# Will this change to a Trainium2 kernel pass its check?

The kernel runs 3 model parts in a row (gemma1b, dsv2, olmo1) on the 8 cores of one Trainium2 chip. It is written with Tile and Bass and kept as a source tree under src/, which a build step joins into one file. The check builds it, runs it in the instruction-level simulator with the race detector on, and compares the outputs with a reference. The source before the change passes.

## The change

~~~diff
--- a/src/common/arena.py
+++ b/src/common/arena.py
@@ -5,6 +5,7 @@
 class Arena:
     def __init__(self, nc):
         self.nc, self.tensors, self.tiny_at = nc, {}, ZONES["CONST"][0]
+        self.at = {}
         self.used = set()
         nc.alloc_sbuf_tensor("arena", [128, sum(size for _, size in ZONES.values()) // 2], mybir.dt.bfloat16)
     def put(self, name, shape, dtype, zone, at):
@@ -13,6 +14,7 @@
             size *= n
         start, room = ZONES[zone]
         assert at % 32 == 0 and at + size <= room, (name, zone, at, size, room)
+        self.at[name] = at
         self.tensors[name] = self.nc.alloc_sbuf_tensor_at(name, list(shape), dtype, offset=BASE + start + at)
         return self.tensors[name]
     def tiny(self, name, shape, dtype):
--- a/src/common/stream.py
+++ b/src/common/stream.py
@@ -1,8 +1,6 @@
 from src.common.lanes import Mark
 def tiles(dram, k0, k1, p=128):
     return dram[p * k0 : p * k1, :].rearrange("(k p) c -> p k c", p=p)
-def columns(total, each):
-    return [slice(c, min(c + each, total)) for c in range(0, total, each)]
 class Stream:
     def __init__(self, k, depth=16):
         self.k, self.depth, self.count = k, depth, 0
--- a/src/dsv2/inputs.py
+++ b/src/dsv2/inputs.py
@@ -1,8 +1,8 @@
 import concourse.bass as bass
 from src.common.consts import Batch
 from src.common.kit import BF
-from src.common.stream import columns, tiles
-from src.dsv2.config import D, FF, HIDDEN, PAD
+from src.common.stream import tiles
+from src.dsv2.config import FF, HIDDEN, PAD
 def load_small(k):
     batch = Batch(k, k.pool, "dsv2_small")
     for name in ("cos", "sin"):
@@ -15,18 +15,16 @@
 def load_tiles(k, name, k0, k1, after=()):
     out = {"w_q": "d_wq_raw", "w_lift": "d_lift", "w_o": "d_wo"}[name]
     k.m.setdefault(("loaded", out), []).append(k.stream.load(k.sb[out][:, k0:k1, :], tiles(k.ins[f"dsv2_{name}"], k0, k1), after))
-def load_up(k, name, c, after):
-    out, c = k.sb[f"d_{name}"][:, 0 : FF * 16].rearrange("p (k c) -> p k c", c=FF), columns(FF, FF // 2)[c]
-    for k0 in (0, 8):
-        src = tiles(k.ins[f"dsv2_w_{name}"], k0, k0 + 8)[:, :, c]
-        k.m.setdefault(f"d_{name}", []).append(k.stream.load(out[:, k0 : k0 + 8, c], src, after))
+def load_up(k, name, k0, k1, after):
+    out = k.sb[f"d_{name}"][:, FF * k0 : FF * k1].rearrange("p (k c) -> p k c", c=FF)
+    k.m.setdefault(f"d_{name}", []).append(k.stream.load(out, tiles(k.ins[f"dsv2_w_{name}"], k0, k1), after))
 def pad(k, after):
     k.pool.wait(after)
     for name in ("d_gate", "d_up"):
         k.m["d_pad"] = k.pool.done(k.nc.gpsimd.memset(k.sb[name][:, 16 * FF : 16 * FF + PAD], 0.0))
 def load_down(k, after):
     down, n = k.ins["dsv2_w_down"], HIDDEN[-1][1]
-    for c in columns(D, 256):
-        k.m.setdefault("d_down", []).append(k.stream.load(k.sb["d_down"][:, 0:5, c], tiles(down, 0, 5)[:, :, c], after))
+    for j in range(5):
+        k.m.setdefault("d_down", []).append(k.stream.load(k.sb["d_down"][:, j : j + 1, :], tiles(down, j, j + 1), after))
     k.m["d_down"].append(k.stream.load(k.sb["d_down"][0:n, 5, :], down[640:684, :], after))
 
--- a/src/dsv2/out.py
+++ b/src/dsv2/out.py
@@ -31,7 +31,7 @@
         t = mm(k, k.banks.acc(bank, 128, 1), sb["x2_sq"][:, m, _cols(g)], sb["ones"][:, 0:1], m == 0, m == 1, mark=m == 1)
     k.dve.wait(t)
     a = k.banks.free[bank] = copy(k.dve, sb["xg_src"].bitcast(F32)[:, g, 128:129], k.banks.acc(bank, 128, 1))
-    before = [k.m["y0b", 2], k.m["y0_rows", 2].read if g else None]
+    before = [k.m["y0b", 2], k.m["y0_rows", 2].read] if g else []
     k.m["xg", g] = k.exchange.gather(sb[f"xg{g}"].bitcast(I32)[:], sb["xg_src"].bitcast(I32)[:, g, :], "R p c -> S p R c", after=[a, k.m["xg_src", g], *before])
 def token_scales(k, g, bank):
     sb = k.sb
--- a/src/dsv2/plan.py
+++ b/src/dsv2/plan.py
@@ -12,7 +12,7 @@
     at = row("D", at, ("qn", [128, 2, 256], BF), ("q_raw", [128, 256], BF), ("q_rot", [128, 256], BF), ("d_t1", [128, 128], F32),
         ("d_t2", [128, 128], F32), ("d_cosT", [128, 256], BF), ("d_sinT", [128, 256], BF), ("d_mix_src", [128, 2, 128], BF),
         ("k_rot", [128, 256], BF), ("kn", [128, 2, 256], BF), ("fold", [128, 384], F32))
-    assert at <= 60096
+    assert k.sb.at["fold"] == 58304 and at <= 60096
     row("D", 60096, ("x2", [128, 2, 256], F32))
     row("D", 0, ("lat_sq0", [128, 4, 128], BF), ("lat_r0", [128, 128], F32), ("d_prob0", [128, 2, 128], F32), ("d_probn0", [128, 2, 128], BF),
         ("d_probT0", [128, 2, 128], BF), ("d_v", [128, 2, 256], BF), ("d_mix0", [128, 8, 2, 128], BF))
@@ -24,6 +24,7 @@
     row("D", 0, ("r2", [128, 256], F32), ("d_a", [128, 6, 128], BF))
     row("D", 3584, ("y1_tok", [128, 2, 256], BF), *((f"d_hid{g}", [128, 6, n], BF) for g, (_, n) in enumerate(GROUPS)), ("y1b", [128, 2, 256], BF))
     row("D", 8704, *((f"d_y_src{g}", [128, 8, 2, n], BF) for g, (_, n) in enumerate(GROUPS)))
-    row("D", 32768, *((f"d_y_dst{g}", [128, 8, 2, n], BF) for g, (_, n) in enumerate(GROUPS)))
+    for g, place_ in enumerate((58560, 43712, 32768)):
+        row("D", place_, (f"d_y_dst{g}", [128, 8, 2, GROUPS[g][1]], BF))
     row("B", 24576, ("y1_all0", [128, 8, 256], BF), ("y1_all1", [128, 8, 256], BF))
 
--- a/src/gemma1b/inputs.py
+++ b/src/gemma1b/inputs.py
@@ -1,7 +1,7 @@
 import numpy as np
 import concourse.bass as bass
 from src.common.consts import NEVER, Batch, inline
-from src.common.stream import columns, tiles
+from src.common.stream import tiles
 from src.gemma1b.config import FF, GROUPS, HIDDEN, KT, PAD, WINDOW
 def masks():
     out = []
@@ -25,9 +25,8 @@
     k.m.setdefault(name, []).append(k.stream.load(out, tiles(k.ins[f"gemma1b_{name}"], k0, k1), after))
 def load_down(k, k0, k1, after=()):
     down, n, full = k.ins["gemma1b_w_down"], HIDDEN[-1][1], min(k1, 6)
-    for c in columns(1152, 288):
-        if k0 < full:
-            k.m.setdefault("w_down", []).append(k.stream.load(k.sb["w_down"][:, k0:full, c], tiles(down, k0, full)[:, :, c], after))
+    if k0 < full:
+        k.m.setdefault("w_down", []).append(k.stream.load(k.sb["w_down"][:, k0:full, :], tiles(down, k0, full), after))
     if k1 == 7:
         k.m.setdefault("w_down", []).append(k.stream.load(k.sb["w_down"][0:n, 6, :], down[768:864, :], after))
 def pad(k):
--- a/src/olmo1/attend.py
+++ b/src/olmo1/attend.py
@@ -49,7 +49,7 @@
     sb, out = k.sb, k.banks.acc(bank, 128, PAIRS)
     k.pe.wait(k.m["o_pT"], k.m["o_v"], k.banks.free[bank] if first == 0 else None)
     for pair in range(first, last):
-        v = sb["o_v0"][:, pair, :] if pair < 64 else sb["o_v1"][:, pair - 64, :]
+        v = sb["o_v0"][:, pair, :] if pair < 64 else sb[f"o_v{pair // 16 - 3}"][:, pair % 16, :]
         t = mm(k, out[:, pair : pair + 1], v, sb["o_pT"][:, pair : pair + 1], True, True, mark=pair == last - 1)
     if last == PAIRS:
         k.dve.wait(k.m["o_new v"], t)
--- a/src/olmo1/inputs.py
+++ b/src/olmo1/inputs.py
@@ -8,7 +8,7 @@
     k.m.setdefault(("o_w", i), []).append(k.stream.load(out, tiles(k.ins[f"olmo1_w_{name}"], k0, k1), after))
 def load_values(k, part, after):
     h, b = divmod(CHUNK * part, 48)
-    out = k.sb["o_v0"][:, CHUNK * part : CHUNK * part + CHUNK, :] if part < 4 else k.sb["o_v1"][:, CHUNK * (part - 4) : CHUNK * (part - 3), :]
+    out = k.sb["o_v0"][:, CHUNK * part : CHUNK * part + CHUNK, :] if part < 4 else k.sb[f"o_v{part - 3}"][:]
     k.m.setdefault("o_v", []).append(k.stream.load(out, k.ins["olmo1_v_past"][b : b + CHUNK, h, :, :].rearrange("b s e -> s b e"), after))
 def load_wo(k, after):
     k.m["o_wo"] = k.stream.load(k.sb["o_wo"][:], tiles(k.ins["olmo1_w_o"], 0, 16), after)
--- a/src/olmo1/plan.py
+++ b/src/olmo1/plan.py
@@ -7,7 +7,9 @@
     at = row("C", 0, ("o_v0", [128, 64, 128], BF), ("y1T", [128, 8, 2, 48], BF), ("o_c", [128, 16, 48], BF), ("o_sq", [128, 16, 48], BF),
              ("o_mix", [128, 8, 2, 48], BF))
     assert at <= 22656
-    row("D", 43712, ("o_v1", [128, 32, 128], BF), ("o_wo", [128, 16, 256], BF))
+    row("D", 36864, ("o_v1", [128, 16, 128], BF))
+    at = row("D", 46272, ("o_v2", [128, 16, 128], BF), ("o_wo", [128, 16, 256], BF))
+    assert at == 58560
     at = row("D", 40960, ("o_e", [96, 128], F32), ("o_p", [96, 128], BF), ("o_pT", [128, 96], BF), ("o_qk", [128, 4, 48], BF),
              ("o_vT", [128, 96], F32), ("o_q", [128, 96], BF), ("o_qxk", [128, 96], F32))
     assert at <= 43712
--- a/src/schedule.py
+++ b/src/schedule.py
@@ -76,114 +76,108 @@
     consts.turn_gains(k, 6)
     fold.turn_tables(k, 7)
     d_inputs.load_kv(k, [k.m["mix"], k.m["kr", "q", 1], k.m["xo"]])
-    for k0 in (0, 8):
-        d_inputs.load_tiles(k, "w_q", k0, k0 + 8)
+    d_inputs.load_tiles(k, "w_q", 0, 4)
     out.w_o(k, 0)
     for g in range(3):
         out.residual(k, g, (1, 6, 7)[g], 0)
     act_tables.use(k, "gelu")
 def stream_for_dsv2(k):
     done = [k.m["x1", 2], k.m["y_attn"]]
-    inputs.load_down(k, 2, 7, k.m["hT", 0])
+    d_inputs.load_tiles(k, "w_q", 4, 10, k.m["hT", 0])
+    inputs.load_down(k, 2, 7)
+    d_inputs.load_tiles(k, "w_q", 10, 16)
     d_inputs.load_tiles(k, "w_lift", 0, 4)
     d_inputs.load_tiles(k, "w_o", 0, 16)
     d_inputs.pad(k, done)
-    for half in (0, 1):
-        for name in ("gate", "up"):
-            d_inputs.load_up(k, name, half, done)
+    for name in ("gate", "up"):
+        for k0 in (0, 4, 8, 12):
+            d_inputs.load_up(k, name, k0, k0 + 4, done)
 UP = ((0, 2), (1, 3))
 def gemma1b_down(k, g, banks=(0, 1, 2)):
     for c in range(3):
         mlp.down_part(k, g, c, banks[c], c == 1)
 def gemma1b_mlp(k):
     up = lambda g, j: mlp.up_tile(k, g, j, UP[j % 2])
+    late = lambda j: mlp.late_tile(k, 2, j, UP[j % 2])
     for j in range(7):
         up(0, j)
         for i in {1: (0, 1), 2: (2, 3), 3: (4, 5), 4: (6, 7), 5: (8,)}.get(j, ()):
             fold.fold_tile(k, "wkv", i)
-    fold.fold_tile(k, "wq", 0)
+    for j in range(7):
+        up(1, j)
+        if j > 1:
+            fold.fold_tile(k, "wq", 2 * j - 4), fold.fold_tile(k, "wq", min(2 * j - 3, 8))
     gemma1b_down(k, 0, (4, 5, 6))
-    for j in range(3):
-        up(1, j)
-        fold.fold_tile(k, "wq", 2 * j + 1), fold.fold_tile(k, "wq", 2 * j + 2)
-    act_tables.use(k, "exp")
-    up(1, 3)
+    act_tables.use(k, "exp")
+    gemma1b_down(k, 1, (7, 4, 5))
+    fold.fold_lift(k)
+    late(0), late(1)
     finish.start(k, 0, 7)
-    up(1, 4)
+    late(2)
     finish.end(k, 0, 4)
-    up(1, 5)
+    late(3)
     finish.send(k, 0, 5)
+    late(4)
+    finish.start(k, 1, 6)
+    late(5)
+    finish.end(k, 1, 7)
+    late(6)
+    finish.send(k, 1, 4)
     act_tables.use(k, "gelu")
-    up(1, 6)
-    fold.fold_tile(k, "wq", 7), fold.fold_tile(k, "wq", 8)
-    act_tables.use(k, "exp")
-    gemma1b_down(k, 1)
-    fold.fold_lift(k)
+    mlp.late_act(k, 2)
+    act_tables.use(k, "exp")
+    gemma1b_down(k, 2)
 def queries(k, g, banks):
     for part, bank in zip((2, 0, 1), banks):
         project.query_tile(k, g, part, bank)
     project.rotate_queries(k, g, banks[0])
+def lift_half(k, g, banks):
+    a, b, c, d = banks
+    lift.latent_squares(k, g)
+    lift.keys(k, g, 0, a)
+    lift.keys(k, g, 1, b)
+    lift.latent_scales(k, g, c)
+    lift.values(k, g, d)
+    lift.scale_keys(k, g, 0, a)
+    lift.scale_keys(k, g, 1, b)
 def dsv2_attention(k):
-    late = lambda j: mlp.late_tile(k, 2, j, UP[j % 2])
     project.latents(k, 0, 4)
+    project.rotate_keys(k, 0, 3)
     queries(k, 0, (5, 6, 7))
-    project.rotate_keys(k, 0, 4)
-    late(0)
-    finish.start(k, 1, 4)
-    lift.latent_squares(k, 0)
-    late(1)
-    finish.end(k, 1, 5)
-    lift.keys(k, 0, 0, 6)
-    lift.keys(k, 0, 1, 7)
-    lift.latent_scales(k, 0, 4)
-    finish.send(k, 1, 5)
-    lift.values(k, 0, 5)
-    lift.scale_keys(k, 0, 0, 6)
-    lift.scale_keys(k, 0, 1, 7)
-    late(2)
+    finish.rows(k, 0, (0, 1))
+    project.latents(k, 1, 4)
+    project.rotate_keys(k, 1, 3)
+    queries(k, 1, (5, 6, 7))
+    finish.rows(k, 1, (0, 1))
+    lift_half(k, 0, (4, 5, 2, 3))
     d_attend.scores(k, 0, 0, 6)
     d_attend.scores(k, 0, 1, 7)
-    late(3), late(4)
-    d_attend.turn_probs(k, 0, 0, 4)
-    d_attend.turn_probs(k, 0, 1, 5)
+    lift_half(k, 1, (4, 5, 0, 1))
+    d_attend.turn_probs(k, 0, 0, 2)
+    d_attend.turn_probs(k, 0, 1, 3)
     d_attend.mix(k, 0, 0, 6)
     d_attend.mix(k, 0, 1, 7)
-    late(5)
-    project.latents(k, 1, 4)
-    queries(k, 1, (5, 6, 7))
-    project.rotate_keys(k, 1, 4)
-    late(6)
-    act_tables.use(k, "gelu")
-    mlp.late_act(k, 2)
-    act_tables.use(k, "exp")
-    lift.latent_squares(k, 1)
-    gemma1b_down(k, 2)
-    lift.keys(k, 1, 0, 6)
-    lift.keys(k, 1, 1, 7)
-    lift.latent_scales(k, 1, 4)
-    lift.values(k, 1, 5)
-    lift.scale_keys(k, 1, 0, 6)
-    lift.scale_keys(k, 1, 1, 7)
-    d_out.w_o(k, 0, 4)
-    d_attend.scores(k, 1, 0, 6)
-    d_attend.scores(k, 1, 1, 7)
-    finish.rows(k, 0, (0, 1))
-    finish.start(k, 2, 2)
-    finish.rows(k, 1, (0, 1))
-    finish.end(k, 2, 3)
-    d_out.residual(k, 0, 4)
-    d_attend.turn_probs(k, 1, 0, 5)
-    d_out.send(k, 0, 0)
-    d_attend.turn_probs(k, 1, 1, 4)
+    d_attend.scores(k, 1, 0, 4)
+    d_attend.scores(k, 1, 1, 5)
+    finish.start(k, 2, 0)
+    finish.end(k, 2, 1)
+    d_attend.turn_probs(k, 1, 0, 2)
+    d_attend.turn_probs(k, 1, 1, 3)
     d_attend.mix(k, 1, 0, 6)
     d_attend.mix(k, 1, 1, 7)
-    finish.rows(k, 2, (2, 3))
+    finish.rows(k, 2, (0, 1))
+    d_out.w_o(k, 0, 4)
+    d_out.residual(k, 0, 4)
+    d_out.send(k, 0, 0)
+    d_out.w_o(k, 1, 5)
+    d_out.residual(k, 1, 5)
+    d_out.send(k, 1, 1)
     o_project.prepare(k)
 def stream_for_olmo1(k):
-    d_inputs.load_down(k, k.m["folded"])
+    d_inputs.load_down(k, [k.m["folded"], k.m["kvT", 1]])
     k.m["kT free"] = k.m["up done", 2]
     for c in (0, 1):
-        o_inputs.load_keys(k, c, [k.m["query", 1, 1], k.m["down", 2]])
+        o_inputs.load_keys(k, c, [k.m["xg", 0], k.m["down", 2]])
     for i in range(3):
         for k0 in (0, 8):
             o_inputs.load_projection(k, i, k0, k0 + 8, ())
@@ -198,13 +192,9 @@
         for n in quads:
             d_mlp.down(k, g, n // 2, n % 2, banks[n], n % 2 == 1)
     d_out.token_scales(k, 0, 5)
-    up(0, 0), up(0, 1), up(0, 2)
-    d_out.w_o(k, 1, 4)
-    d_out.residual(k, 1, 4)
-    up(0, 3), up(0, 4)
-    d_out.send(k, 1, 5)
-    up(0, 5)
     act_tables.use(k, "silu")
+    for j in range(6):
+        up(0, j)
     d_mlp.act(k, 0)
     up(1, 0)
     down(0, 0, 1, 2, 3, banks=(4, 5, 6, 7))
~~~

## Review

The change moves stream order, tile placements in zone D and the order of the engines; nothing has been printed yet. This look opens the schedule before the change: which loads, waits and phase order surround the lines that the change edits?

~~~text
$ cat -n src/schedule.py | sed -n '1,80p'
1	from src.common import act_tables, consts
2	from src.common.warm import warm
3	from src.dsv2 import attend as d_attend
4	from src.dsv2 import fold, lift, project, rows
5	from src.dsv2 import inputs as d_inputs
6	from src.dsv2 import mlp as d_mlp
7	from src.dsv2 import out as d_out
8	from src.gemma1b import attend, finish, inputs, mlp, out, qkv, tables, turn_x
9	from src.olmo1 import attend as o_attend
10	from src.olmo1 import inputs as o_inputs
11	from src.olmo1 import keys as o_keys
12	from src.olmo1 import out as o_out
13	from src.olmo1 import project as o_project
14	def gemma1b_attention(k):
15	    k.read_core_index()
16	    consts.load_first(k)
17	    inputs.load_x(k)
18	    inputs.load_small(k)
19	    act_tables.use(k, "exp")
20	    inputs.load_qkv(k, "w_k")
21	    inputs.load_tables(k)
22	    inputs.load_qkv(k, "w_q")
23	    inputs.load_qkv(k, "w_v")
24	    inputs.load_out(k)
25	    for k0 in (0, 3, 6):
26	        inputs.load_up(k, "w_gate", k0, k0 + 3)
27	    inputs.pad(k)
28	    k.exchange.prime()
29	    consts.load_second(k)
30	    d_inputs.load_small(k)
31	    warm(k, 12, 7)
32	    consts.first_gain(k)
33	    turn_x.turn_tile(k, 0)
34	    turn_x.turn_tile(k, 1)
35	    for kt in range(2, 9):
36	        turn_x.turn_tile(k, kt)
37	        qkv.keys(k, kt - 2)
38	        if kt in (3, 5):
39	            turn_x.token_squares(k, (3, 5).index(kt))
40	    turn_x.token_squares(k, 2)
41	    qkv.keys(k, 7)
42	    qkv.keys(k, 8)
43	    turn_x.token_scales(k)
44	    tables.spread_gains(k, 1)
45	    tables.build(k, "k", 1)
46	    qkv.project(k, "q", 0)
47	    qkv.rotate(k, "k", 0, 0)
48	    qkv.project(k, "q", 1)
49	    qkv.rotate(k, "k", 1, 1)
50	    qkv.turn_rotated(k, "k", 0, 0)
51	    tables.build(k, "q", 1)
52	    qkv.project(k, "v", 0)
53	    qkv.rotate(k, "k", 2, 0)
54	    qkv.turn_rotated(k, "k", 1, 1)
55	    qkv.rotate(k, "q", 0, 1)
56	    qkv.values(k, 0)
57	    qkv.project(k, "v", 1)
58	    inputs.load_up(k, "w_up", 0, 3, k.pe.last)
59	    inputs.load_up(k, "w_up", 3, 6)
60	    qkv.turn_rotated(k, "k", 2, 0)
61	    qkv.rotate(k, "q", 1, 0)
62	    qkv.turn_rotated(k, "q", 0, 1)
63	    attend.scores(k, 0, 2)
64	    qkv.values(k, 1)
65	    qkv.project(k, "v", 2)
66	    inputs.load_up(k, "w_up", 6, 9, k.pe.last)
67	    qkv.turn_rotated(k, "q", 1, 0)
68	    attend.scores(k, 1, 3)
69	    qkv.values(k, 2)
70	    turn_x.own_x(k, 6)
71	    inputs.load_down(k, 0, 2, k.pe.last)
72	    attend.turn_probs(k, 0, 4)
73	    attend.turn_probs(k, 1, 5)
74	    attend.mix(k, 7)
75	def gemma1b_out(k):
76	    consts.turn_gains(k, 6)
77	    fold.turn_tables(k, 7)
78	    d_inputs.load_kv(k, [k.m["mix"], k.m["kr", "q", 1], k.m["xo"]])
79	    for k0 in (0, 8):
80	        d_inputs.load_tiles(k, "w_q", k0, k0 + 8)
~~~

The first 80 lines of src/schedule.py end inside gemma1b_out, so the later phases are not yet shown. This look reads lines 160 to 239: what do stream_for_olmo1, the dsv2 mlp phase and the olmo1 phases do?

~~~text
$ cat -n src/schedule.py | sed -n '160,239p'
160	    gemma1b_down(k, 2)
161	    lift.keys(k, 1, 0, 6)
162	    lift.keys(k, 1, 1, 7)
163	    lift.latent_scales(k, 1, 4)
164	    lift.values(k, 1, 5)
165	    lift.scale_keys(k, 1, 0, 6)
166	    lift.scale_keys(k, 1, 1, 7)
167	    d_out.w_o(k, 0, 4)
168	    d_attend.scores(k, 1, 0, 6)
169	    d_attend.scores(k, 1, 1, 7)
170	    finish.rows(k, 0, (0, 1))
171	    finish.start(k, 2, 2)
172	    finish.rows(k, 1, (0, 1))
173	    finish.end(k, 2, 3)
174	    d_out.residual(k, 0, 4)
175	    d_attend.turn_probs(k, 1, 0, 5)
176	    d_out.send(k, 0, 0)
177	    d_attend.turn_probs(k, 1, 1, 4)
178	    d_attend.mix(k, 1, 0, 6)
179	    d_attend.mix(k, 1, 1, 7)
180	    finish.rows(k, 2, (2, 3))
181	    o_project.prepare(k)
182	def stream_for_olmo1(k):
183	    d_inputs.load_down(k, k.m["folded"])
184	    k.m["kT free"] = k.m["up done", 2]
185	    for c in (0, 1):
186	        o_inputs.load_keys(k, c, [k.m["query", 1, 1], k.m["down", 2]])
187	    for i in range(3):
188	        for k0 in (0, 8):
189	            o_inputs.load_projection(k, i, k0, k0 + 8, ())
190	def turn_keys(k, banks, *halves):
191	    for n in halves:
192	        o_keys.turn_half(k, n // 2, n % 2, banks[n % 2], n % 2 == 1)
193	        if n % 2 and n // 2 < 4:
194	            o_inputs.load_keys(k, n // 2 + 2, k.m["keys read", n // 2])
195	def dsv2_mlp_and_olmo1(k):
196	    up = lambda g, j: d_mlp.up_tile(k, g, j, UP[j % 2])
197	    def down(g, *quads, banks=(0, 1, 2, 3)):
198	        for n in quads:
199	            d_mlp.down(k, g, n // 2, n % 2, banks[n], n % 2 == 1)
200	    d_out.token_scales(k, 0, 5)
201	    up(0, 0), up(0, 1), up(0, 2)
202	    d_out.w_o(k, 1, 4)
203	    d_out.residual(k, 1, 4)
204	    up(0, 3), up(0, 4)
205	    d_out.send(k, 1, 5)
206	    up(0, 5)
207	    act_tables.use(k, "silu")
208	    d_mlp.act(k, 0)
209	    up(1, 0)
210	    down(0, 0, 1, 2, 3, banks=(4, 5, 6, 7))
211	    turn_keys(k, (4, 5), 0, 1)
212	    up(1, 1)
213	    turn_keys(k, (4, 5), 2, 3)
214	    up(1, 2)
215	    d_mlp.finish(k, 0, 6)
216	    o_project.send(k)
217	    up(1, 3)
218	    turn_keys(k, (4, 5), 4, 5)
219	    up(1, 4)
220	    up(1, 5)
221	    d_mlp.act(k, 1)
222	    act_tables.use(k, "exp")
223	    o_project.center(k, 4)
224	    d_out.token_scales(k, 1, 5)
225	    up(2, 0)
226	    down(1, 0, 1)
227	    for i in range(3):
228	        o_project.project(k, i, 5)
229	    o_project.token_scales(k, 4)
230	    down(1, 2, 3)
231	    turn_keys(k, (6, 7), 6, 7)
232	    o_project.rotate(k, 4, 5)
233	    turn_keys(k, (6, 7), 8, 9)
234	    up(2, 1)
235	    turn_keys(k, (6, 7), 10, 11)
236	    for part in (2, 3, 4, 5, 0, 1):
237	        o_inputs.load_values(k, part, [k.m["d_out", 1], k.m["xg", 1], k.m["keys read", 5] if part == 0 else None])
238	    o_inputs.load_wo(k, ())
239	    o_attend.scores(k, 0, 96, 4)
~~~

The lines of src/schedule.py do not show where tiles are placed. This look opens the placement file for dsv2: which tiles of zone D lie at which offsets, next to the moved d_y_dst tiles?

~~~text
$ cat -n src/dsv2/plan.py | sed -n '1,60p'
1	from src.common.kit import BF, F32
2	from src.dsv2.config import FF, GROUPS, PAD
3	def place(k):
4	    row = k.sb.row
5	    row("C", 0, ("d_wq", [128, 9, 384], BF), ("d_wkv", [128, 9, 192], BF), ("d_lift", [128, 4, 512], BF), ("d_wo", [128, 16, 256], BF),
6	        ("d_down", [128, 6, 2048], BF))
7	    row("C", 27264, ("d_wq_raw", [128, 16, 384], BF), ("d_wkv_raw", [128, 16, 192], BF))
8	    row("A", 0, ("d_gate", [128, 16 * FF + PAD], BF), ("d_up", [128, 16 * FF + PAD], BF))
9	    at = row("D", 43712, *((f"yr{h}", [128, 8, 11, 16], BF) for h in (0, 1)),
10	             *((f"kvT{h}", [128, 512], BF) for h in (0, 1)), *((f"kv_src{h}", [128, 64], BF) for h in (0, 1)),
11	             *((f"k_raw{h}", [128, 128], BF) for h in (0, 1)))
12	    at = row("D", at, ("qn", [128, 2, 256], BF), ("q_raw", [128, 256], BF), ("q_rot", [128, 256], BF), ("d_t1", [128, 128], F32),
13	        ("d_t2", [128, 128], F32), ("d_cosT", [128, 256], BF), ("d_sinT", [128, 256], BF), ("d_mix_src", [128, 2, 128], BF),
14	        ("k_rot", [128, 256], BF), ("kn", [128, 2, 256], BF), ("fold", [128, 384], F32))
15	    assert at <= 60096
16	    row("D", 60096, ("x2", [128, 2, 256], F32))
17	    row("D", 0, ("lat_sq0", [128, 4, 128], BF), ("lat_r0", [128, 128], F32), ("d_prob0", [128, 2, 128], F32), ("d_probn0", [128, 2, 128], BF),
18	        ("d_probT0", [128, 2, 128], BF), ("d_v", [128, 2, 256], BF), ("d_mix0", [128, 8, 2, 128], BF))
19	    row("D", 8704, ("lat_sq1", [128, 4, 128], BF), ("lat_r1", [128, 128], F32), ("d_probn1", [128, 2, 256], BF), ("d_probT1", [128, 2, 256], BF))
20	    row("D", 13312, ("d_mix1", [128, 8, 2, 128], BF))
21	    row("D", 17408, ("xg1", [128, 8, 258], BF), ("d_prob1", [128, 2, 256], F32))
22	    row("D", 27136, ("xg0", [128, 8, 258], BF), ("xg_src", [128, 2, 258], BF))
23	    row("D", 12288, ("x2_sq", [128, 2, 256], BF))
24	    row("D", 0, ("r2", [128, 256], F32), ("d_a", [128, 6, 128], BF))
25	    row("D", 3584, ("y1_tok", [128, 2, 256], BF), *((f"d_hid{g}", [128, 6, n], BF) for g, (_, n) in enumerate(GROUPS)), ("y1b", [128, 2, 256], BF))
26	    row("D", 8704, *((f"d_y_src{g}", [128, 8, 2, n], BF) for g, (_, n) in enumerate(GROUPS)))
27	    row("D", 32768, *((f"d_y_dst{g}", [128, 8, 2, n], BF) for g, (_, n) in enumerate(GROUPS)))
28	    row("B", 24576, ("y1_all0", [128, 8, 256], BF), ("y1_all1", [128, 8, 256], BF))
~~~

The dsv2 placement does not show the olmo1 tiles. This look opens the olmo1 placement: which tiles lie near the moved o_v1, o_v2 and o_wo in zone D?

~~~text
$ cat -n src/olmo1/plan.py | sed -n '1,60p'
1	from src.common.kit import BF, F32
2	def place(k):
3	    row = k.sb.row
4	    row("B", 0, ("o_kT", [128, 96, 128], BF), ("o_w", [128, 16, 768], BF))
5	    row("B", 24576 + 8192, ("y2_all", [48, 8, 256], BF))
6	    row("C", 0, ("o_keys", [128, 2, 16, 128], BF))
7	    at = row("C", 0, ("o_v0", [128, 64, 128], BF), ("y1T", [128, 8, 2, 48], BF), ("o_c", [128, 16, 48], BF), ("o_sq", [128, 16, 48], BF),
8	             ("o_mix", [128, 8, 2, 48], BF))
9	    assert at <= 22656
10	    row("D", 43712, ("o_v1", [128, 32, 128], BF), ("o_wo", [128, 16, 256], BF))
11	    at = row("D", 40960, ("o_e", [96, 128], F32), ("o_p", [96, 128], BF), ("o_pT", [128, 96], BF), ("o_qk", [128, 4, 48], BF),
12	             ("o_vT", [128, 96], F32), ("o_q", [128, 96], BF), ("o_qxk", [128, 96], F32))
13	    assert at <= 43712
14	    row("D", 25600, ("o_cg", [128, 16, 48], BF))
15	    row("D", 31232, ("o_s", [128, 96], F32))
~~~

Set against the placement files, the diff shows d_y_dst0 moving to 58560 over the tile fold, d_y_dst1 to 43712 over yr0, o_v1 to 36864 and o_v2 to 46272. Hazards to close: these overlaps, the wait lost by the gather of xg0, and engine order. The olmo1 plan shows o_e from 40960 and o_wo after o_v1, but not the gemma1b tiles of zone D. This look lists the gemma1b placement: which tiles lie from 32768 to 40960, or from 43712 up?

~~~text
$ cat -n src/gemma1b/plan.py | sed -n '1,60p'
1	from src.common.kit import BF, F32
2	from src.gemma1b.config import EACH, FF, GROUPS, KT, OWN, PAD
3	BLOCK = 8704
4	def place(k):
5	    row = k.sb.row
6	    row("A", 0, ("x_tok", [128, 3, 1152], BF), ("xT", [128, 9, 384], BF), ("w_k", [128, 9, 256], BF), ("w_v", [128, 9, 256], BF),
7	        ("w_q", [128, 9, 256], BF), ("w_o", [128, 8, 1152], BF))
8	    row("B", 0, ("w_gate", [128, KT * FF + PAD], BF), ("w_up", [128, KT * FF + PAD], BF), ("w_down", [128, 7, 1152], BF))
9	    row("C", 22656, ("junk", [128, 3, 1152], BF), ("x48", [48, 1152], BF))
10	    at = row("D", 0, ("mask", [128, 2, 384], BF), ("cos", [128, 3, 128], BF), ("sin", [128, 3, 128], BF), ("head_gains", [1, 512], BF),
11	             ("ck", [128, 3, 256], F32), ("sk", [128, 3, 256], F32), ("cq", [128, 2, 256], F32), ("sq", [128, 2, 256], F32),
12	             ("kT", [128, 2, 384], BF), ("qT", [128, 2, 192], BF), ("v", [128, 3, 256], BF), ("t1", [128, 2, 256], F32),
13	             ("t2", [128, 2, 256], F32), ("kr", [128, 2, 256], BF), ("prob", [128, 2, 384], F32), ("probn", [128, 2, 384], BF),
14	             ("probT", [128, 3, 192], BF))
15	    at = row("D", at, ("mix_src", [128, 8, 2, 24], BF), ("mix", [128, 8, 2, 24], BF), ("cos_q", [128, 2, 128], BF), ("sin_q", [128, 2, 128], BF))
16	    assert at <= 32768
17	    at = row("D", 32768, ("xo", [128, KT, OWN], BF), ("x1", [128, KT, OWN], F32))
18	    for slot in (0, 1):
19	        at = row("D", at, (f"nsq{slot}", [128, KT, EACH], BF), (f"yg{slot}", [128, KT, EACH], F32), (f"x1g{slot}", [128, KT, EACH], F32))
20	    for g in range(GROUPS):
21	        at = row("D", at, (f"h_src{g}", [128, KT, EACH], BF), (f"yr_src{g}", [128, KT + 2, EACH], BF))
22	    at = row("D", at, ("y0_tok", [16, 1152], BF))
23	    assert at <= 43712
24	    for g in range(GROUPS):
25	        row("D", BLOCK * g, (f"hT{g}", [128, 8, KT, EACH], BF), (f"hid{g}", [128, 7, 128], BF), (f"y_src{g}", [128, 8, KT, EACH], BF),
26	            (f"y_dst{g}", [128, 8, KT, EACH], BF))
27	    row("D", BLOCK * 2 + 2304 + 1792, ("gate2", [128, 7, 128], BF))
28	    row("D", BLOCK * GROUPS, ("act1", [128, 2, 128], BF))
~~~

The placement files do not show who orders the gather whose wait the change removes for group 0. This look opens the dsv2 output code: which waits guard xg0, x2 and the residual?

~~~text
$ cat -n src/dsv2/out.py | sed -n '1,60p'
1	import concourse.bass as bass
2	from src.common.kit import ALU, F32, I32, X
3	from src.common.norms import over_tokens, squares
4	from src.common.ops import copy, mm, rsqrt, tt
5	from src.dsv2.config import YT
6	def _cols(g):
7	    return slice(128 * g, 128 * g + 128)
8	def w_o(k, g, bank):
9	    sb = k.sb
10	    k.pe.wait(k.m["d_mix", g], k.m["loaded", "d_wo"], k.banks.free[bank])
11	    for m in (0, 1):
12	        for j in range(16):
13	            k.m["d_out", g] = mm(k, k.banks.acc(bank, 128, 128, 128 * m), sb["d_wo"][:, j, 128 * m : 128 * m + 128],
14	                                 sb[f"d_mix{g}"][:, j // 2, j % 2, :], j == 0, j == 15, mark=j == 15)
15	def residual(k, g, bank):
16	    sb, dve = k.sb, k.dve
17	    shape = lambda a: a.rearrange("p (r o t) -> p r o t", r=8, o=1)
18	    dve.wait(k.m["d_out", g], k.m["gains"])
19	    for m in (0, 1):
20	        x = sb[f"yr{g}"][:, :, bass.ds((k.dve_pid * 2 + m) % YT, 1), :]
21	        a = tt(dve, shape(sb["x2"][:, m, _cols(g)]), shape(k.banks.acc(bank, 128, 128, 128 * m)), x, ALU.add)
22	    k.banks.free[bank] = k.m["x2", g] = a
23	    dve.wait(a)
24	    e = tt(dve, sb["xg_src"][:, g, 0:256].rearrange("p (m t) -> p m t", m=2), sb["x2"][:, :, _cols(g)], over_tokens(k.g["d_m"], 128), ALU.mult)
25	    k.m["xg_src", g] = e
26	    k.m["x2_sq", g] = squares(k, sb["x2"][:, :, _cols(g)], a, sb["x2_sq"][:, :, _cols(g)])
27	def send(k, g, bank):
28	    sb = k.sb
29	    k.pe.wait(k.m["x2_sq", g], k.m["ones"], k.banks.free[bank])
30	    for m in (0, 1):
31	        t = mm(k, k.banks.acc(bank, 128, 1), sb["x2_sq"][:, m, _cols(g)], sb["ones"][:, 0:1], m == 0, m == 1, mark=m == 1)
32	    k.dve.wait(t)
33	    a = k.banks.free[bank] = copy(k.dve, sb["xg_src"].bitcast(F32)[:, g, 128:129], k.banks.acc(bank, 128, 1))
34	    before = [k.m["y0b", 2], k.m["y0_rows", 2].read if g else None]
35	    k.m["xg", g] = k.exchange.gather(sb[f"xg{g}"].bitcast(I32)[:], sb["xg_src"].bitcast(I32)[:, g, :], "R p c -> S p R c", after=[a, k.m["xg_src", g], *before])
36	def token_scales(k, g, bank):
37	    sb = k.sb
38	    total, scale = sb.tiny(f"x2_total{g}", [128, 1], F32), sb.tiny(f"x2_scale{g}", [128, 1], F32)
39	    k.dve.wait(k.m["xg", g])
40	    parts = sb[f"xg{g}"].bitcast(F32)[:, :, 128:129].rearrange("p r c -> p c r")
41	    a = k.dve.done(k.nc.vector.tensor_reduce(out=total[:], in_=parts, axis=X, op=ALU.add))
42	    k.act.wait(a, k.m["eps"])
43	    a = rsqrt(k, scale[:], scale[:], total[:], 1.0 / 2048, sb["eps"][:])
44	    k.pe.wait(a, k.m["ident_f"], k.banks.free[bank])
45	    t = mm(k, k.banks.acc(bank, 128, 128), scale[:].to_broadcast([128, 128]), sb["ident_f"][:], True, True, mark=True)
46	    k.dve.wait(t)
47	    k.m["r2", g] = k.banks.free[bank] = copy(k.dve, sb["r2"][:, _cols(g)], k.banks.acc(bank, 128, 128))
~~~

The placement files do not show how finish.start, finish.end, finish.send and finish.rows use banks, tiles and waits. This look opens that file: which writers and readers do y0b and y0_rows have, and what writes yr0?

~~~text
$ cat -n src/gemma1b/finish.py | sed -n '1,80p'
1	from src.common.kit import ALU, F32, I32
2	from src.common.norms import squares, token_scale
3	from src.common.ops import act_copy, tt, turn
4	from src.gemma1b.config import EACH, KT
5	from src.gemma1b.mlp import total
6	from src.gemma1b.out import norm_end, norm_start, own
7	def start(k, g, bank):
8	    y, ready = total(k, g, bank)
9	    k.banks.free[bank] = norm_start(k, g, y, ready, k.g["g_m2"])
10	def y0_of(k, g):
11	    return k.sb[f"yr_src{g}"][:, 0:9, :]
12	def end(k, g, bank):
13	    sb, y = k.sb, y0_of(k, g)
14	    a = norm_end(k, g, bank)
15	    k.dve.wait(a)
16	    k.m["y0b", g] = k.m["norm free", g % 2] = tt(k.dve, y, sb[f"yg{g % 2}"][:], sb["x1"][:, :, own(g)], ALU.add)
17	    if g < 2:
18	        k.m["y0 sq", g] = squares(k, y, k.m["y0b", g], sb[f"nsq{g % 2}"][:])
19	def send(k, g, bank):
20	    sb, src = k.sb, k.sb[f"yr_src{g}"]
21	    ones = [sb["twos"][:] if kt < 7 else sb["ones"][:] for kt in range(KT)]
22	    ready = [k.m["y0 sq", g], k.m["twos"]]
23	    scale = src.bitcast(F32)[:].rearrange("p a b -> p (a b)")[:, 72:88]
24	    a = k.m["norm free", g % 2] = token_scale(k, sb[f"nsq{g % 2}"][:], ready, scale, 2048, bank, ones)
25	    k.m["yr", g] = k.exchange.gather(sb[f"yr{g}"].bitcast(I32)[:].rearrange("p r a b -> p r (a b)"), src.bitcast(I32)[:].rearrange("p a b -> p (a b)"),
26	                                      "R p f -> S p R f", after=[a, k.m["y0b", g]])
27	def rows(k, g, banks):
28	    sb, done, before = k.sb, [], k.m.get("y0 read")
29	    k.pe.wait(k.m["y0b", g])
30	    for b, k0, k1 in ((banks[0], 0, 5), (banks[1], 5, 9)):
31	        k.pe.wait(k.banks.free[b])
32	        for kt in range(k0, k1):
33	            t = turn(k, k.banks.turn(b, EACH, 128, 128 * (kt - k0)), y0_of(k, g)[:, kt, :], k.c["ident"], mark=kt == k1 - 1)
34	        k.act.wait(t, before)
35	        e = k.banks.free[b] = act_copy(k, sb["y0_tok"][:, 128 * k0 : 128 * k1], k.banks.turn(b, EACH, 128 * (k1 - k0)))
36	        done.append(e)
37	    k.m["y0_rows", g] = k.exchange.gather(k.out_rows[g][:, :, :], sb["y0_tok"][:], "R p f -> S R p f", after=done)
38	    k.m["y0 read"] = k.m["y0_rows", g].read
~~~

The placement files do not show how exchanges order a remote write against the receiver's earlier readers. This look opens the exchange code: what do gather and its siblings wait for?

~~~text
$ cat -n src/common/exchange.py | sed -n '1,80p'
1	from concourse import mybir
2	from src.common.lanes import Mark
3	F32 = mybir.dt.float32
4	class Exchange:
5	    def __init__(self, k):
6	        self.k, self.sends = k, 0
7	        self.all_read = []
8	    def _send(self, after, out, in_, **word):
9	        pool = self.k.pool
10	        pool.wait(after)
11	        n, self.sends = self.sends, self.sends + 1
12	        arrived, read = self.k.tc.alloc_semaphore(f"arrived{n}"), self.k.tc.alloc_semaphore(f"read{n}")
13	        trigger = pool.eng.remote_dma_broadcast_einops(out, in_, remote_sem=arrived, local_sem=read, **word)
14	        mark = Mark(arrived, trigger.ins.remote_sem_inc())
15	        mark.read = Mark(read, pool.eng.remote_dma_broadcast_local_sem_inc)
16	        mark.ready = after
17	        self.all_read.append(mark.read)
18	        return mark
19	    def prime(self):
20	        sb = self.k.sb
21	        if "prime_src" not in sb.tensors:
22	            self.k.m["prime_src"] = self.k.pool.done(self.k.nc.gpsimd.memset(sb.tiny("prime_src", [128, 2], F32)[:], 0.0))
23	        landing = sb.tiny(f"prime{self.sends}", [128, 8, 2], F32)
24	        self.all_read.append(self.gather(landing[:], sb["prime_src"][:], "R p c -> S p R c", after=[self.k.m["prime_src"]]))
25	    def gather(self, out, in_, word, after=()):
26	        return self._send(after, out, in_, repeat=word)
27	    def scatter(self, out, in_, word, after=()):
28	        return self._send(after, out, in_, rearrange=word)
~~~

The looks gave the offsets, and finish.rows and d_out.send tie xg1 to y0_rows 2; the lost wait on y0b 2 for xg0 and the tiles moved under yr0 and fold stay open. The looks did not show who writes and reads the tile fold, over which d_y_dst0 now lies from 58560. This look opens the fold code: which engines write and read fold, and what sets folded?

~~~text
$ cat -n src/dsv2/fold.py | sed -n '1,80p'
1	from src.common.kit import ALU, BF, F32
2	from src.common.ops import copy, stt, ts, turn
3	def _pairs(out, src, temp):
4	    if out.shape[1] == 192:
5	        return [(out, src, temp)]
6	    by_head = lambda a: a.rearrange("p (h c) -> p h c", h=2)
7	    return [(by_head(out[:, 0:256]), by_head(src)[:, :, 0:128], by_head(temp)[:, :, 0:128]),
8	            (by_head(out[:, 256:384]), by_head(src)[:, :, 128:192], by_head(temp)[:, :, 128:192])]
9	def fold_tile(k, what, j):
10	    sb, dve, g = k.sb, k.dve, k.g["d_a"]
11	    dest, raw, n = sb[f"d_{what}"], sb[f"d_{what}_raw"], {"wkv": 192, "wq": 384}[what]
12	    temp = sb["fold"][:, 0:n]
13	    dve.wait(k.m.get(f"d_{what}_raw"), k.m.get(("loaded", f"d_{what}_raw")), k.m["gains"], k.m.get("folded"))
14	    if j < 7:
15	        a = ts(dve, temp, raw[:, j + 9, :], g[:, j + 9 : j + 10], ALU.mult)
16	        dve.wait(a)
17	    for out, src, t in _pairs(dest[:, j, :], raw[:, j, :], temp):
18	        if j < 7:
19	            a = stt(dve, out, src, g[:, j : j + 1], t, ALU.mult, ALU.add)
20	        else:
21	            a = ts(dve, out, src, g[:, j : j + 1], ALU.mult)
22	    k.m["folded"] = k.m[f"d_{what}"] = a
23	def fold_lift(k):
24	    k.dve.wait(k.m["loaded", "d_lift"], k.m["gains"])
25	    for j in range(4):
26	        k.m["d_lift"] = ts(k.dve, k.sb["d_lift"][:, j, :], k.sb["d_lift"][:, j, :], k.g["d_c"][:, j : j + 1], ALU.mult)
27	def turn_tables(k, bank):
28	    wide = k.sb["fold"][:].bitcast(BF)[:, 0:512].rearrange("p (a b c d) -> p a b c d", a=2, b=2, c=4)
29	    k.pool.wait(k.m["dsv2_small"])
30	    for at, name in enumerate(("cos", "sin")):
31	        for i in (0, 1):
32	            a = copy(k.pool, wide[:, at, i], k.sb[f"d_{name}"][:, i, :].unsqueeze(1).to_broadcast([128, 4, 32]))
33	    k.pe.wait(a, k.banks.free[bank])
34	    for at in (0, 1):
35	        for i in (0, 1):
36	            src = wide[:, at, i].rearrange("p a b -> p (a b)")
37	            t = turn(k, k.banks.turn(bank, 128, 128, 256 * at + 128 * i), src, k.c["ident"], mark=i == 1)
38	    k.act.wait(t)
39	    from_psum = lambda name, at: k.act.done(k.nc.scalar.copy(k.sb[name][:], k.banks.turn(bank, 128, 256, at)))
40	    from_psum("d_cosT", 0)
41	    k.m["d_tables"] = k.banks.free[bank] = from_psum("d_sinT", 256)
42	    k.m["folded"] = t
~~~

fold_tile's temporaries end at DVE. The tiles moved under yr0 stay open. This look opens the dsv2 projection for the readers of yr0, now that both groups run back to back.

~~~text
$ cat -n src/dsv2/project.py | sed -n '1,80p'
1	import concourse.bass as bass
2	from src.common.kit import ALU, F32
3	from src.common.ops import mm, tt
4	from src.dsv2.config import YT
5	def y_of(k, g):
6	    return k.sb[f"yr{g}"][:, :, 0:9, :]
7	def r_of(k, g):
8	    return k.sb[f"yr{g}"].bitcast(F32)[:].rearrange("p r a b -> p r (a b)")[:, :, 72:88]
9	def latents(k, g, bank):
10	    sb, out, y = k.sb, k.banks.acc(bank, 128, 192), y_of(k, g)
11	    k.pe.wait(k.m["yr", g], k.m["d_wkv"], k.banks.free[bank])
12	    for kt in range(YT):
13	        mm(k, out[:, 0:64], sb["d_wkv"][:, kt, 0:128], y[:, bass.ds(k.pe_parity * 4, 4), kt, :], kt == 0, kt == YT - 1)
14	    for kt in range(YT):
15	        t = mm(k, out[:, 64:192], sb["d_wkv"][:, kt, 64:192], y[:, :, kt, :], kt == 0, kt == YT - 1, mark=kt == YT - 1)
16	    k.dve.wait(t, k.m["yr", g])
17	    quarter = lambda a: a.rearrange("p (a b) -> p a b", a=4)
18	    e = tt(k.dve, quarter(sb[f"kv_src{g}"][:]), quarter(out[:, 0:64]), r_of(k, g)[:, bass.ds(k.dve_pid % 2 * 4, 4), :], ALU.mult)
19	    k.m["kvT", g] = k.exchange.gather(sb[f"kvT{g}"][:].rearrange("p (r t) -> p r t", r=8), sb[f"kv_src{g}"][:], "R p t -> S p R t", after=[e])
20	    every = lambda a: a.rearrange("p (a b) -> p a b", a=8)
21	    k.m["k_raw", g] = k.banks.free[bank] = tt(k.dve, every(sb[f"k_raw{g}"][64:128, :]), every(out[64:128, 64:192]), r_of(k, g)[64:128], ALU.mult)
22	def _cols(g):
23	    return slice(128 * g, 128 * g + 128)
24	def query_tile(k, g, part, bank):
25	    sb = k.sb
26	    k.pe.wait(k.m["yr", g], k.m["d_wq"], k.banks.free[bank])
27	    for kt in range(YT):
28	        t = mm(k, k.banks.acc(bank, 128, 128), sb["d_wq"][:, kt, 128 * part : 128 * part + 128], y_of(k, g)[:, :, kt, :],
29	               kt == 0, kt == YT - 1, mark=kt == YT - 1)
30	    k.dve.wait(t, k.m["yr", g])
31	    out = sb["q_raw"][:, _cols(g)] if part == 2 else sb["qn"][:, part, _cols(g)]
32	    by_core = lambda a: a.rearrange("p (a b) -> p a b", a=8)
33	    e = tt(k.dve, by_core(out), by_core(k.banks.acc(bank, 128, 128)), r_of(k, g), ALU.mult)
34	    k.m["query", g, part] = k.banks.free[bank] = e
35	def _rotate(k, out, raw, ready, bank, g, swap, twice=None):
36	    sb, dve, acc = k.sb, k.dve, k.banks.acc(bank, 128, 256)
37	    k.pe.wait(ready, k.m["consts"], k.banks.free[bank])
38	    t = mm(k, acc[:, 0:128], swap, raw, True, True, mark=twice is None)
39	    if twice is not None:
40	        t = mm(k, acc[:, 128:256], twice, raw, True, True, mark=True)
41	        raw = acc[:, 128:256]
42	    dve.wait(t, k.m["d_tables"], k.m.get("d_t free"))
43	    tt(dve, sb["d_t1"][:], raw, sb["d_cosT"][:, _cols(g)], ALU.mult)
44	    b = k.banks.free[bank] = tt(dve, sb["d_t2"][:], acc[:, 0:128], sb["d_sinT"][:, _cols(g)], ALU.mult)
45	    dve.wait(b)
46	    k.m["d_t free"] = tt(dve, out, sb["d_t1"][:], sb["d_t2"][:], ALU.add)
47	    return k.m["d_t free"]
48	def rotate_queries(k, g, bank):
49	    k.m["q_rot", g] = _rotate(k, k.sb["q_rot"][:, _cols(g)], k.sb["q_raw"][:, _cols(g)], k.m["query", g, 2], bank, g, k.c["swap64"])
50	def rotate_keys(k, g, bank):
51	    rows = slice(64, 128)
52	    raw = k.sb[f"k_raw{g}"][rows, :]
53	    k.m["k_rot", g] = _rotate(k, k.sb["k_rot"][:, _cols(g)], raw, k.m["k_raw", g], bank, g, k.c["swap_twice"][rows, :], k.c["twice"][rows, :])
~~~

The looks did not show who sends into d_y_dst0, d_y_dst1 and d_y_dst2. This look opens the dsv2 MLP: after which waits are these remote writes sent, and who reads the landing tiles?

~~~text
$ cat -n src/dsv2/mlp.py | sed -n '1,80p'
1	from src.common.kit import ACT, ALU
2	from src.common.ops import act_copy, activate, copy, mm, tt
3	from src.dsv2.config import FF, GROUPS, HIDDEN, half
4	def _product(k, g, j, w, bank):
5	    (_, n), (h, c0), h0 = GROUPS[g], half(g), HIDDEN[j][0]
6	    k.pe.wait(k.m["d_pad"], k.m[w], k.m["xg", h], k.banks.free[bank])
7	    for kt in range(16):
8	        t = mm(k, k.banks.acc(bank, 128, n), k.sb[w][:, FF * kt + h0 : FF * kt + h0 + 128], k.sb[f"xg{h}"][:, kt // 2, 128 * (kt % 2) + c0 : 128 * (kt % 2) + c0 + n],
9	               kt == 0, kt == 15, mark=kt == 15)
10	    return t
11	def up_tile(k, g, j, banks):
12	    sb, (c0, n), size = k.sb, GROUPS[g], HIDDEN[j][1]
13	    for w, bank, out in (("d_gate", banks[0], sb["d_a"]), ("d_up", banks[1], sb[f"d_hid{g}"])):
14	        t = _product(k, g, j, w, bank)
15	        k.dve.wait(t, k.m["r2", half(g)[0]], k.m.get("d_a free"))
16	        k.m["d_ab", g] = k.banks.free[bank] = tt(k.dve, out[0:size, j, 0:n], k.banks.acc(bank, size, n), sb["r2"][0:size, c0 : c0 + n], ALU.mult)
17	def act(k, g):
18	    sb, n, size = k.sb, GROUPS[g][1], HIDDEN[-1][1]
19	    parts = ((slice(0, 128), slice(0, 5)), (slice(0, size), slice(5, 6)))
20	    k.act.wait(k.m["d_ab", g])
21	    for rows, tiles in parts:
22	        s = activate(k, sb["d_a"][rows, tiles, 0:n], sb["d_a"][rows, tiles, 0:n], ACT.Silu)
23	    k.dve.wait(s)
24	    for rows, tiles in parts:
25	        hid = sb[f"d_hid{g}"][rows, tiles, :]
26	        k.m["d_hid", g] = k.m["d_a free"] = tt(k.dve, hid, sb["d_a"][rows, tiles, 0:n], hid, ALU.mult)
27	def down(k, g, i, quad, bank, on_act):
28	    sb, n, src = k.sb, GROUPS[g][1], k.sb[f"d_y_src{g}"]
29	    y = k.banks.acc(bank, 128, 4 * n).rearrange("p (s t) -> p s t", s=4)
30	    k.pe.wait(k.m["d_down"], k.m["d_hid", g], k.banks.free[bank])
31	    for s in range(4):
32	        m = 2 * (4 * quad + s) + i
33	        for j, (_, size) in enumerate(HIDDEN):
34	            t = mm(k, y[:, s, :], sb["d_down"][0:size, j, 128 * m : 128 * m + 128], sb[f"d_hid{g}"][0:size, j, :], j == 0, j == 5, mark=j == 5)
35	    lane = k.act if on_act else k.dve
36	    lane.wait(t)
37	    out = src[:, 4 * quad : 4 * quad + 4, i, :]
38	    e = k.banks.free[bank] = act_copy(k, out, y) if on_act else copy(k.dve, out, y)
39	    k.m["d_y part", g, i, quad] = e
40	    if i and quad:
41	        parts = [k.m["d_y part", g, a, b] for a in (0, 1) for b in (0, 1)]
42	        k.m["d_y", g] = k.exchange.scatter(sb[f"d_y_dst{g}"][:], src[:], "R p S i t -> S p R i t", after=parts)
43	def finish(k, g, bank):
44	    sb, (c0, n) = k.sb, GROUPS[g]
45	    y = k.banks.acc(bank, 128, 2 * n)
46	    k.pe.wait(k.m["d_y", g], k.banks.free[bank])
47	    for r in range(8):
48	        t = mm(k, y, k.c["ident"], sb[f"d_y_dst{g}"][:, r, :, :], r == 0, r == 7, mark=r == 7)
49	    k.dve.wait(t)
50	    cols, y = slice(c0, c0 + n), y.rearrange("p (i t) -> p i t", i=2)
51	    k.m["y1b", g] = k.banks.free[bank] = tt(k.dve, sb["y1b"][:, :, cols], y, sb["x2"][:, :, cols], ALU.add)
~~~

The earlier lines showed the readers of yr0 in project.py and out.py but not a complete list, nor whether columns has other users. This look greps the source: who names yr, fold, columns, d_y_dst and o_v1?

~~~text
$ grep -rnE 'columns\(|import.*columns|"yr"|"yr[{]|yr\{|"fold"|d_y_dst|o_v1|GROUPS =|act_tables.use|def use|CHUNK =|def half' src
src/olmo1/config.py:3:CHUNK = 16
src/olmo1/inputs.py:11:    out = k.sb["o_v0"][:, CHUNK * part : CHUNK * part + CHUNK, :] if part < 4 else k.sb["o_v1"][:, CHUNK * (part - 4) : CHUNK * (part - 3), :]
src/olmo1/plan.py:10:    row("D", 43712, ("o_v1", [128, 32, 128], BF), ("o_wo", [128, 16, 256], BF))
src/olmo1/attend.py:52:        v = sb["o_v0"][:, pair, :] if pair < 64 else sb["o_v1"][:, pair - 64, :]
src/gemma1b/inputs.py:4:from src.common.stream import columns, tiles
src/gemma1b/inputs.py:28:    for c in columns(1152, 288):
src/gemma1b/finish.py:25:    k.m["yr", g] = k.exchange.gather(sb[f"yr{g}"].bitcast(I32)[:].rearrange("p r a b -> p r (a b)"), src.bitcast(I32)[:].rearrange("p a b -> p (a b)"),
src/schedule.py:19:    act_tables.use(k, "exp")
src/schedule.py:84:    act_tables.use(k, "gelu")
src/schedule.py:109:    act_tables.use(k, "exp")
src/schedule.py:116:    act_tables.use(k, "gelu")
src/schedule.py:119:    act_tables.use(k, "exp")
src/schedule.py:156:    act_tables.use(k, "gelu")
src/schedule.py:158:    act_tables.use(k, "exp")
src/schedule.py:207:    act_tables.use(k, "silu")
src/schedule.py:222:    act_tables.use(k, "exp")
src/schedule.py:250:    act_tables.use(k, "silu")
src/common/act_tables.py:2:def use(k, name):
src/common/stream.py:4:def columns(total, each):
src/common/consts.py:8:def half_swap(width):
src/dsv2/config.py:6:GROUPS = ((0, 48), (48, 80), (128, 128))
src/dsv2/config.py:7:def half(g):
src/dsv2/inputs.py:4:from src.common.stream import columns, tiles
src/dsv2/inputs.py:19:    out, c = k.sb[f"d_{name}"][:, 0 : FF * 16].rearrange("p (k c) -> p k c", c=FF), columns(FF, FF // 2)[c]
src/dsv2/inputs.py:29:    for c in columns(D, 256):
src/dsv2/mlp.py:42:        k.m["d_y", g] = k.exchange.scatter(sb[f"d_y_dst{g}"][:], src[:], "R p S i t -> S p R i t", after=parts)
src/dsv2/mlp.py:48:        t = mm(k, y, k.c["ident"], sb[f"d_y_dst{g}"][:, r, :, :], r == 0, r == 7, mark=r == 7)
src/dsv2/project.py:6:    return k.sb[f"yr{g}"][:, :, 0:9, :]
src/dsv2/project.py:8:    return k.sb[f"yr{g}"].bitcast(F32)[:].rearrange("p r a b -> p r (a b)")[:, :, 72:88]
src/dsv2/project.py:11:    k.pe.wait(k.m["yr", g], k.m["d_wkv"], k.banks.free[bank])
src/dsv2/project.py:16:    k.dve.wait(t, k.m["yr", g])
src/dsv2/project.py:26:    k.pe.wait(k.m["yr", g], k.m["d_wq"], k.banks.free[bank])
src/dsv2/project.py:30:    k.dve.wait(t, k.m["yr", g])
src/dsv2/plan.py:9:    at = row("D", 43712, *((f"yr{h}", [128, 8, 11, 16], BF) for h in (0, 1)),
src/dsv2/plan.py:14:        ("k_rot", [128, 256], BF), ("kn", [128, 2, 256], BF), ("fold", [128, 384], F32))
src/dsv2/plan.py:27:    row("D", 32768, *((f"d_y_dst{g}", [128, 8, 2, n], BF) for g, (_, n) in enumerate(GROUPS)))
src/dsv2/fold.py:12:    temp = sb["fold"][:, 0:n]
src/dsv2/fold.py:28:    wide = k.sb["fold"][:].bitcast(BF)[:, 0:512].rearrange("p (a b c d) -> p a b c d", a=2, b=2, c=4)
src/dsv2/out.py:20:        x = sb[f"yr{g}"][:, :, bass.ds((k.dve_pid * 2 + m) % YT, 1), :]
~~~

The function columns has users in two input files, and yr0's readers are project.py and out.py line 20. No hazard that was named has been found to fire. The question for the check is whether the remote writes into d_y_dst0 and d_y_dst1 stay ordered behind fold and yr0.

## Verdict

1. The change reorders attention, changes banks, moves d_y_dst and o_v tiles, and drops xg0's wait on y0b 2. Formerly y0b 2 likely guarded d_y_dst0 over xo and x1.
2. d_y_dst0 now covers 58560 to 60096, over fold (58304 to 59840). Its senders pass xg 0 (mlp.py 6), which each receiver sends after residual 0; folds precede that on DVE and PE.
3. d_y_dst1 covers 43712 to 46272, over yr0. half(1) needs just xg 0, but yr0's last reader is residual 0 (out.py 20), before xg_src. yr1 starts at 46528.
4. d_y_dst2 covers 32768 to 36864, over xo and x1. Its senders pass xg 1, which keeps y0b 2 and the y0_rows 2 read.
5. o_v1 (36864 to 40960) lies over yr_src and y0_tok; load_values waits d_out 1 and xg 1. o_v2 starts at 46272 and o_wo ends at 58560, so neither meets d_y_dst. Indexing matches: 64 to o_v1, 80 to o_v2.
6. Banks wait on free. Sends in pool order form no cycle.
7. The greatest risk is item 3; it holds.

Forecast: passes.

## The check

~~~text
tile_stack_gemma1b_dsv2_olmo1.py: 42 modules, 1546 lines
Relative error of output 0 in the simulator: 4.993e-03
Relative error of output 1 in the simulator: 6.618e-03
Relative error of output 2 in the simulator: 7.546e-03
1 passed
~~~

## What the pass rests on

The check passed, so the placements, counts and orders held. The changed load_keys wait on xg 0 is one candidate for the wait that matters most, since o_keys lies over d_wq. This look asks: do the library lines show whether the race detector judges by order or by time?

~~~text
$ grep -rnE 'RaceCondition|race_detect|vector.?clock|happens.?before' lib/concourse
(library or docs, not printed)
~~~

The library grep's answer is not yet known. This look asks of src: which lines of the changed schedule wait on xg 0, kvT 1 and down 2 ahead of the key loads, and is the load_keys line single?

~~~text
$ grep -rnE 'load_keys\(|"xg", |"kvT", 1|"down", 2|sp\.wait|k\.sp' src
src/olmo1/inputs.py:3:def load_keys(k, chunk, after):
src/gemma1b/inputs.py:21:    k.m["x48"] = [k.stream.load(x48[16 * g : 16 * g + 16, :], x[bass.ds(k.sp_pid * 16 + 128 * g, 16), :]) for g in range(GROUPS)]
src/schedule.py:177:    d_inputs.load_down(k, [k.m["folded"], k.m["kvT", 1]])
src/schedule.py:180:        o_inputs.load_keys(k, c, [k.m["xg", 0], k.m["down", 2]])
src/schedule.py:188:            o_inputs.load_keys(k, n // 2 + 2, k.m["keys read", n // 2])
src/schedule.py:227:        o_inputs.load_values(k, part, [k.m["d_out", 1], k.m["xg", 1], k.m["keys read", 5] if part == 0 else None])
src/schedule.py:247:        k.finished.output(k.sp, name, arrival)
src/common/finished.py:4:        self.lanes = (k.pe, k.act, k.dve, k.pool, k.sp)
src/common/stream.py:9:        sp = self.k.sp
src/common/stream.py:10:        sp.wait(after)
src/common/stream.py:14:            sp.wait(Mark(self.ring[slot], 16 * turn))
src/dsv2/inputs.py:13:    k.m["d_wkv_raw"] = [k.stream.load(raw[:, :, 0:128], kv[:, :, bass.ds((k.sp_pid // 2) * 128, 128)], after),
src/dsv2/mlp.py:6:    k.pe.wait(k.m["d_pad"], k.m[w], k.m["xg", h], k.banks.free[bank])
src/dsv2/out.py:35:    k.m["xg", g] = k.exchange.gather(sb[f"xg{g}"].bitcast(I32)[:], sb["xg_src"].bitcast(I32)[:, g, :], "R p c -> S p R c", after=[a, k.m["xg_src", g], *before])
src/dsv2/out.py:39:    k.dve.wait(k.m["xg", g])
~~~

The library grep named RaceCondition and a vector_clock import but did not show whether the detector judges by order or by time. The source grep showed a single two-chunk load_keys line in src/schedule.py, line 180. The question is whether the kernel still passes when that line loses its wait on xg 0.

The wait on xg 0 at src/schedule.py line 180 guards d_wq, placed at offset 0 of zone C for 9 * 384 * 2 = 6912 bytes, against the first two loads into o_keys, placed at the same offset 0. PE reads d_wq in query_tile for group 1. Without xg 0, the marks named at lines 177 and 180 are down 2, folded and kvT 1; folded is a DVE mark of fold_tile, kvT 1 follows the latents matmuls on PE, and all three are set ahead of those queries in the changed order. The loads should then be unordered with the reads of d_wq and end in a data race.

~~~diff
--- a/src/schedule.py
+++ b/src/schedule.py
@@ -177,7 +177,7 @@
     d_inputs.load_down(k, [k.m["folded"], k.m["kvT", 1]])
     k.m["kT free"] = k.m["up done", 2]
     for c in (0, 1):
-        o_inputs.load_keys(k, c, [k.m["xg", 0], k.m["down", 2]])
+        o_inputs.load_keys(k, c, [k.m["down", 2]])
     for i in range(3):
         for k0 in (0, 8):
             o_inputs.load_projection(k, i, k0, k0 + 8, ())
~~~

A data race: the race detector likely raises RaceCondition for the SP load into o_keys against PE matmuls of query_tile, line 28 of src/dsv2/project.py, that read d_wq for group 1.

~~~text
tile_stack_gemma1b_dsv2_olmo1.py: 42 modules, 1546 lines
E   concourse.bass_interp.WorkerRaceCondition: Worker process crashed during simulation: 1 (exit code 1), 2 (exit code 1), 3 (exit code 1), 4 (exit code 1), 5 (exit code 1), 6 (exit code 1), 7 (exit code 1), 8 (exit code 1)
E   Worker 1 raised bass_rust.RaceCondition: Single-core race (core 0)
E   WRITE(timed_kernel/o_keys_219) without proper synchronization with prior op READ(timed_kernel/d_wq_155) which is PE instruction #977, but this WRITE is only synchronized with PE instructions through #974. The current op is SDMA packets on HWDGE queue of SP (qSPDynamicHW) engines 0,1,2,3,4,5,6,7,8,9,10,11,12,13,14,15 (#42 on engine 0).
E   Prior Instruction I-2039 :  PE Matmult out=[dt.float32@bank5_set:[[512, 128], [1, 128]]] in=[dt.bfloat16@timed_kernel/yr1_165_set:[[1408, 128], [176, 8], [1, 16]], dt.bfloat16@timed_kernel/d_wq_155_set+256:[[3456, 128], [1, 128]]] start_tensor_calc=True stop_tensor_calc=False tile_size=(128, 128) tile_position=(0, 0)  layer=timed_kernel
E   Current Instruction I-2461 :  SP DMACopy wait:S[stream10]>=32 out=[dt.bfloat16@timed_kernel/o_keys_219_set:[[4096, 128], [128, 16], [1, 128]]] in=[dt.bfloat16@olmo1_k_past_set:[[128, 128], [32768, 16], [1, 128]]] queue=qSPDynamicHW mode=Copy oob_is_err=True cce_op=AluOpType.bypass single_packet=False ant_dge_precooked=True  update:S[stream10]+=16 layer=timed_kernel
E   Prior READ AP: PhysicalAccessPattern(ap=[[3456, 128], [1, 128]], offset=256, dtype=dt.bfloat16, dynamic_ap_info=None, memref='timed_kernel/d_wq_155', memsetref='timed_kernel/d_wq_155_set', shape_register=None, bass_ap=None)
E   Current WRITE AP: PhysicalAccessPattern(ap=[[4096, 128], [128, 16], [1, 128]], offset=0, dtype=dt.bfloat16, dynamic_ap_info=None, memref='timed_kernel/o_keys_219', memsetref='timed_kernel/o_keys_219_set', shape_register=None, bass_ap=None)
E   Shadow view of prior READ:805
E   Shadow view of current WRITE:1313
E   Prior Instruction Traceback:
E     File "test_sim_stack_gemma1b_dsv2_olmo1.py", line 1161, in test_tile_stack_gemma1b_dsv2_olmo1
E       _rtest()
E     File "test_sim_stack_gemma1b_dsv2_olmo1.py", line 867, in test_tile_stack_gemma1b_dsv2_olmo1
E       _ret = tile_stack_gemma1b_dsv2_olmo1_kernel(tc, ins, outs)
E     File "src/main.py:25, in tile_stack_gemma1b_dsv2_olmo1_kernel
E       schedule__run(k)
E     File "src/schedule.py:255, in schedule__run
E       schedule__dsv2_attention(k)
E     File "src/schedule.py:150, in schedule__dsv2_attention
E       schedule__queries(k, 1, (5, 6, 7))
E     File "src/schedule.py:132, in schedule__queries
E       dsv2_project__query_tile(k, g, part, bank)
E     File "src/dsv2/project.py:28, in dsv2_project__query_tile
E       t = common_ops__mm(k, k.banks.acc(bank, 128, 128), sb["d_wq"][:, kt, 128 * part : 128 * part + 128], dsv2_project__y_of(k, g)[:, :, kt, :],
E     File "src/common/ops.py:3, in common_ops__mm
E       inst = k.nc.tensor.matmul(out, lhsT=lhsT, rhs=rhs, start=start, stop=stop)
E   Current Instruction Traceback:
E     File "test_sim_stack_gemma1b_dsv2_olmo1.py", line 1161, in test_tile_stack_gemma1b_dsv2_olmo1
E       _rtest()
E     File "test_sim_stack_gemma1b_dsv2_olmo1.py", line 867, in test_tile_stack_gemma1b_dsv2_olmo1
E       _ret = tile_stack_gemma1b_dsv2_olmo1_kernel(tc, ins, outs)
E     File "src/main.py:25, in tile_stack_gemma1b_dsv2_olmo1_kernel
E       schedule__run(k)
E     File "src/schedule.py:256, in schedule__run
E       schedule__stream_for_olmo1(k)
E     File "src/schedule.py:180, in schedule__stream_for_olmo1
E       olmo1_inputs__load_keys(k, c, [k.m["down", 2]])
E     File "src/olmo1/inputs.py:5, in olmo1_inputs__load_keys
E       k.m["keys", chunk] = k.stream.load(k.sb["o_keys"][:, chunk % 2], k.ins["olmo1_k_past"][b : b + olmo1_config__CHUNK, h, :, :].rearrange("b s e -> s b e"), after)
E     File "src/common/stream.py:15, in load
E       sp.eng.dma_start(out=out, in_=in_).then_inc(self.ring[slot], 16)
E   caused by RuntimeError: in instruction I-2461: OpDebugInfo(OpDebugInfoData { op_name: None, tensorizer_id: None, filename: Some("tile_stack_gemma1b_dsv2_olmo1.py"), lineno: Some(144), bass_funcname: Some("common_stream__Stream.load"), kernel_name: Some("test_tile_stack_gemma1b_dsv2_olmo1:timed_kernel"), 
E   (The other workers' errors are in this exception's `raised`, and on stderr.)
1 failed
~~~

## Why

In the changed kernel, src/schedule.py line 180 makes SP wait on xg 0 before the first two loads into o_keys, which starts at offset 0 of zone C, as does d_wq. PE reads d_wq in query_tile, whose products DVE awaits; residual and send of group 0, which make xg 0, follow both groups' queries. Without that wait the run ended in RaceCondition: the o_keys write was synchronized with PE only through instruction 974, while a group 1 read of d_wq was instruction 977. The runs do not isolate the moved d_y_dst and o_v tiles, new banks, or the y0b 2 wait dropped for xg 0. In these versions, the o_keys loads over d_wq held behind a mark set after the last group 1 read of d_wq (query 1 1 before, xg 0 after) and failed without it.

Read before the verdict: src/schedule.py:1-80, src/schedule.py:160-239, src/dsv2/plan.py:1-60, src/olmo1/plan.py:1-60, src/gemma1b/plan.py:1-60, src/dsv2/out.py:1-60, src/gemma1b/finish.py:1-80, src/common/exchange.py:1-80, src/dsv2/fold.py:1-80, src/dsv2/project.py:1-80, src/dsv2/mlp.py:1-80.
